# Will this change to a Trainium2 kernel pass its check?

The kernel runs 3 model parts in a row (persimmon, moonl, qwen317) on the 8 cores of one Trainium2 chip. It is written with Tile and Bass and kept as a source tree under src/, which a build step joins into one file. The check builds it, runs it in the instruction-level simulator with the race detector on, and compares the outputs with a reference. The source before the change passes.

## The change

~~~diff
--- a/src/common/consts.py
+++ b/src/common/consts.py
@@ -16,13 +16,21 @@
         self.eps = {eps: ctx.tile("eps", [P, 1], F32) for eps in (1e-5, 1e-6)}
     def first(self, ctx):
         nc = ctx.nc
-        nc.scalar.preload_act_table_set("natural_log_exp_and_others")
-        for eps, tile in self.eps.items():
-            nc.vector.memset(tile[:], eps)
+        rows = ctx.tile("vec_rows", [ROWS, P], BF)
+        self.at, n = {}, 0
+        for name, count in VECTORS:
+            small(ctx, rows[n : n + count, :], ctx.ins[name].rearrange("(k p) -> k p", p=P))
+            self.at[name] = n
+            n += count
         nc.gpsimd.memset(self.ident[:], 1.0)
         nc.gpsimd.affine_select(self.ident[:], self.ident[:], pattern=[[-1, P]], compare_op=ALU.is_equal,
                                 fill=0.0, base=0, channel_multiplier=1)
-        self._vectors(ctx)
+        for eps, tile in self.eps.items():
+            nc.vector.memset(tile[:], eps)
+        turned = ctx.mem.bank("vecT", [P, ROWS], BF, 7)
+        nc.tensor.transpose(turned[:], rows[:], self.ident[:ROWS, :ROWS])
+        nc.vector.tensor_copy(self.vec[:], turned[:])
+        nc.scalar.preload_act_table_set("natural_log_exp_and_others")
     def rest(self, ctx):
         nc = ctx.nc
         nc.vector.memset(self.ones[:], 1.0)
@@ -36,16 +44,6 @@
         nc.gpsimd.memset(self.pick_i[:], 0.0)
         for i in range(6):
             nc.gpsimd.tensor_copy(self.pick_i[:, i, OWN * i : OWN * i + OWN], self.pick[:])
-    def _vectors(self, ctx):
-        rows = ctx.tile("vec_rows", [ROWS, P], BF)
-        self.at, n = {}, 0
-        for name, count in VECTORS:
-            small(ctx, rows[n : n + count, :], ctx.ins[name].rearrange("(k p) -> k p", p=P))
-            self.at[name] = n
-            n += count
-        turned = ctx.mem.bank("vecT", [P, ROWS], BF, 7)
-        ctx.nc.tensor.transpose(turned[:], rows[:], self.ident[:ROWS, :ROWS])
-        ctx.nc.vector.tensor_copy(self.vec[:], turned[:])
     def col(self, name, k):
         n = self.at[name] + k
         return self.vec[:, n : n + 1]
--- a/src/common/exchange.py
+++ b/src/common/exchange.py
@@ -1,4 +1,6 @@
-from src.common.types import BF, GROUP, OWN
+from concourse import mybir
+from concourse.replica_groups import get_cc_xor_peer_info
+from src.common.types import BF, CORES, GROUP, OWN
 class Exchange:
     def __init__(self, ctx, outs, stream=None):
         self.ctx = ctx
@@ -24,9 +26,22 @@
     with Exchange(ctx, [out]) as ex:
         return ex.scatter(out, in_, pattern, **sizes)
 def publish(ctx, n, mine, tiles):
-    whole = ctx.nc.dram_tensor(f"whole_{n}", [tiles, 8, OWN, mine.shape[-1]], BF)
+    tc, nc = ctx.tc, ctx.nc
+    whole = nc.dram_tensor(f"whole_{n}", [tiles, CORES, OWN, mine.shape[-1]], BF)
     flat = whole[:, :, :, :].rearrange("i r j f -> (i r j) f")
-    with Exchange(ctx, [flat], stream="publish") as ex:
-        ex.gather(flat, mine, "R (i j) f -> S (i R j) f", j=OWN)
-    return ctx.nc.gpsimd.dma_start(out=ctx.outs[n][:, :], in_=flat)
+    with tc.collective(replica_groups=GROUP, shared_outs=[flat], sems=1, stream="publish") as cc:
+        (got,) = cc.sems
+        for arm in tc.SwitchCoreId([mybir.EngineType.Pool], n=128):
+            rank = arm.logical % CORES
+            own = whole[:, rank, :, :].rearrange("i j f -> (i j) f") if tiles == 1 else whole[:, rank, :, :]
+            if rank:
+                peer = get_cc_xor_peer_info(arm.logical, rank)
+                cc.remote_dma(own, mine, remote_sem=got, pid=peer.peer_pid, routing_id=peer.peer_routing_id,
+                              dma_engine_mask=peer.peer_dma_mask)
+            else:
+                total = sum(bin(get_cc_xor_peer_info(arm.logical + r, r).peer_dma_mask).count("1") for r in range(1, CORES))
+                cc.wait_entry_barrier(synchronizes=[flat])
+                nc.gpsimd.dma_start(out=own, in_=mine)
+                cc.wait_inc(got, total, acquire=[flat])
+                nc.gpsimd.dma_start(out=ctx.outs[n][:, :], in_=flat)
 
--- a/src/common/places.py
+++ b/src/common/places.py
@@ -20,7 +20,8 @@
     "w_up": (8, *(W + 88.5 + 8 * m for m in range(4))),
     "w_down": (8, W, W + 8, W + 16, W + 120.5),
     "h_all": (6, *(A + 6 * k for k in range(4))),
-    "x_ln": (4, A + 56.5), "n1": (4, A + 47), "h_own": (3, A + 51.5),
+    "x_ln": (4, A + 56.5), "n1": (4, A + 48), "h_own": (3, A + 52),
+    "h_in": (6, *(A + 24 + 6 * k for k in range(4))),
     "qkT": (6, A + 24), "v": (3, A + 30), "sq": (2, A + 33, A + 35), "qn": (2, A + 37, A + 39), "turned": (1, A + 41, A + 42),
     "tmp": (2, A + 43, A + 45), "p": (1.5, A + 47, A + 48.5, A + 50), "pT": (1.5, A + 51.5, A + 53, A + 54.5),
     "one": (1 / 32, *(A + 56 + i / 32 for i in range(16))), "mix_out": (3, A + 56.5), "mix_in": (3, A + 59.5),
@@ -43,7 +44,7 @@
     "m_part": (3, A + 55, A + 58), "m_arrived": (3, A, A + 3, A + 6, A + 16, A + 19), "m_y1": (3, W + 116),
 }
 QWEN = {
-    "k_past": (4, W + 106.5, W + 110.5), "v_past": (16, W),
+    "k_past": (4, W + 106.5, W + 110.5, W + 84, A + 10), "v_past": (16, W),
     "kT": (8, W + 16, A + 24), "q_w_qkv": (16, W + 60), "q_w_o": (8, W + 76),
     "q_y1": (3, W + 119), "q_x": (4, W + 24), "q_n": (4, W + 28), "q_part": (4, W + 32), "q_arrived": (4, W + 36), "q_y2": (4, W + 40),
     "q_sq": (2, W + 44), "q_h": (2, W + 46), "q_one": (0.125, W + 122), "q_u": (1, W + 122.25), "q_t": (1, W + 123.25),
--- a/src/common/stream.py
+++ b/src/common/stream.py
@@ -16,6 +16,6 @@
         for k in range(0, count, step or count):
             last = min(k + (step or count), count)
             self.load(tile[:, k:last, :], view[:, k:last, :])
-def small(ctx, out, in_):
-    return ctx.nc.gpsimd.dma_start(out=out, in_=in_)
+def small(ctx, out, in_, queue="scalar"):
+    return getattr(ctx.nc, queue).dma_start(out=out, in_=in_)
 
--- a/src/persimmon/attention.py
+++ b/src/persimmon/attention.py
@@ -5,7 +5,7 @@
 from src.persimmon import config as c
 from src.persimmon import heads, qkv
 from src.persimmon.ln1 import STEP
-BEHIND, AHEAD = 2, 2
+BEHIND, AHEAD = 2, 3
 def scores(ctx, plan, i, h, ring):
     nc, n = ctx.nc, 128 * (i + 1)
     pair, lo = h // 2, 64 * (h % 2)
@@ -45,7 +45,8 @@
             evac.copy(ctx, plan.v[:, project.i, :], project.v[:], on="act")
     turned = {}
     with ctx.tc.manual_schedule(engines={mybir.EngineType.PE}):
-        first = [qkv.Project(ctx, plan, i, *rings) for i, rings in enumerate(((ps_qk, ps_v), (Banks(ctx, "qk", [2]), Banks(ctx, "v", [3]))))]
+        more = [(Banks(ctx, "qk", [bank]), Banks(ctx, "v", [bank + 1])) for bank in (2, 4)]
+        first = [qkv.Project(ctx, plan, i, *rings) for i, rings in enumerate([(ps_qk, ps_v), *more])]
         for k in range(0, c.KT, STEP):
             for project in first:
                 for of_v in range(2):
--- a/src/persimmon/down.py
+++ b/src/persimmon/down.py
@@ -1,10 +1,12 @@
+from concourse import mybir
 from src.common import evac
 from src.common.arena import Banks
 from src.common.exchange import Exchange
 from src.common.types import ALU, BF, CORES, F32, OWN, P
 from src.persimmon import config as c
 CHUNKS = c.WIDTH // 512
-def chunk(ctx, plan, a, ring):
+MIDWAY = 3
+def chunk(ctx, plan, a, ring, midway):
     part = ctx.tile("part", [P, c.TILES, 512], BF)
     for i in range(c.TILES):
         y = ring.next([P, 512], F32)
@@ -12,6 +14,8 @@
             ctx.nc.tensor.matmul(y[:], plan.hid[:, k, i].rearrange("p r j -> p (r j)"), plan.w_down[a][:, k, :],
                                  start=k == 0, stop=k == c.HT - 1)
         evac.copy(ctx, part[:, i, :], y[:])
+        if i == MIDWAY:
+            midway()
     return part
 def collect(ctx, plan, a, ring):
     nc, n, cols = ctx.nc, c.MY_TOKENS, slice(512 * a, 512 * a + 512)
@@ -24,13 +28,13 @@
     plan.arrived = [ctx.tile("arrived", [P, c.TILES, 512], BF) for _ in range(CHUNKS)]
     plan.y = ctx.tile("y0", [c.MY_TOKENS, c.WIDTH], BF)
     ring, sums = Banks(ctx, "down", [0, 1, 2, 3]), Banks(ctx, "sum", [4, 5])
-    with Exchange(ctx, [t[:] for t in plan.arrived]) as ex:
+    def finish(a):
+        if a >= 0:
+            collect(ctx, plan, a, sums)
+            done(a)
+    with Exchange(ctx, [t[:] for t in plan.arrived]) as ex, ctx.tc.manual_schedule(engines={mybir.EngineType.PE}):
         for a in range(CHUNKS):
-            part = chunk(ctx, plan, a, ring)
+            part = chunk(ctx, plan, a, ring, lambda: finish(a - 1))
             ex.scatter(plan.arrived[a][:], part[:], "R (S j) i f -> S (R j) i f", j=OWN)
-            if a:
-                collect(ctx, plan, a - 1, sums)
-                done(a - 1)
-        collect(ctx, plan, CHUNKS - 1, sums)
-        done(CHUNKS - 1)
+    return lambda: finish(CHUNKS - 1)
 
--- a/src/persimmon/heads.py
+++ b/src/persimmon/heads.py
@@ -39,6 +39,6 @@
         nc.gpsimd.tensor_tensor(o4[:, a, :, 32:64], q4[:, a, :, 32:64], wide(plan.table, 32, 64)[:, a], ALU.mult)
         nc.vector.tensor_tensor(t[:, a, :, 0:16], q4[:, a, :, 16:32], wide(plan.swing, 0, 16)[:, a], ALU.mult)
         nc.vector.tensor_tensor(t[:, a, :, 16:32], q4[:, a, :, 0:16], wide(plan.swing, 16, 32)[:, a], ALU.mult)
-        nc.vector.tensor_tensor(o4[:, a, :, 0:32], u[:, a], t[:, a], ALU.add)
+        nc.gpsimd.tensor_tensor(o4[:, a, :, 0:32], u[:, a], t[:, a], ALU.add)
     return out
 
--- a/src/persimmon/ln1.py
+++ b/src/persimmon/ln1.py
@@ -14,7 +14,13 @@
     own, ring = ctx.tile("h_own", [P, c.KT, n], BF), Banks(ctx, "turn1", [6, 7])
     turn.with_gain(ctx, ring, rows, lambda k: own[:, k, :], "persimmon_g_a", "persimmon_b_a", step=STEP)
     plan.h = [ctx.tile("h_all", [P, STEP, CORES, n], BF) for _ in range(c.KT // STEP)]
-    with Exchange(ctx, [h[:] for h in plan.h]) as ex:
-        for k, h in enumerate(plan.h):
-            plan.h_arrived = ex.gather(h[:], own[:, STEP * k : STEP * k + STEP, :], "R p k t -> S p k R t")
+    arrived = [ctx.tile("h_in", [P, CORES, STEP * n], BF) for _ in plan.h]
+    with Exchange(ctx, [h[:] for h in arrived]) as ex:
+        for k, h in enumerate(arrived):
+            plan.h_arrived = ex.gather(h[:], own[:, STEP * k : STEP * k + STEP, :].rearrange("p k t -> p (k t)"))
+    for h, got in zip(plan.h, arrived):
+        by_feature = got[:].rearrange("p r (k t) -> p k r t", t=n)
+        for a in range(STEP):
+            engine = (nc.vector, nc.vector, nc.scalar, nc.gpsimd)[a]
+            (engine.copy if engine is nc.scalar else engine.tensor_copy)(h[:, a], by_feature[:, a])
 
--- a/src/persimmon/ln2.py
+++ b/src/persimmon/ln2.py
@@ -1,7 +1,7 @@
 from src.common import evac, norms, turn
 from src.common.arena import Banks
 from src.common.exchange import Exchange
-from src.common.types import ALU, BF, CORES, F32, P
+from src.common.types import ACT, ALU, BF, CORES, F32, P
 from src.persimmon import config as c
 STEP = 4
 def norm(ctx, plan):
@@ -11,9 +11,13 @@
     norms.moments(ctx, [y[:] for y in plan.x1_ps], n, per, mv)
     norms.inverse_root(ctx, st[:n, 26:27], mv[:, 1:2], c.EPS)
     rows, plan.x1 = ctx.tile("n2", [n, c.WIDTH], BF), ctx.tile("x1", [n, c.WIDTH], F32)
+    nc.vector.tensor_scalar(st[:n, 27:28], mv[:, 0:1], st[:n, 26:27], -1.0, ALU.mult, ALU.mult)
     for k, y in enumerate(plan.x1_ps):
         cols = slice(512 * k, 512 * k + 512)
-        nc.vector.tensor_scalar(rows[:, cols], y[:], mv[:, 0:1], st[:n, 26:27], ALU.subtract, ALU.mult)
+        if k % 2:
+            nc.scalar.activation(rows[:, cols], y[:], ACT.Identity, bias=st[:n, 27:28], scale=st[:n, 26:27])
+        else:
+            nc.vector.tensor_scalar(rows[:, cols], y[:], mv[:, 0:1], st[:n, 26:27], ALU.subtract, ALU.mult)
     for k, y in enumerate(plan.x1_ps):
         nc.scalar.copy(plan.x1[:, 512 * k : 512 * k + 512], y[:])
     return rows
--- a/src/qwen317/loads.py
+++ b/src/qwen317/loads.py
@@ -45,9 +45,9 @@
     raw = ctx.tile("q_raw", [c.ROWS, 4, c.HEAD], BF)
     for n, name in enumerate(("cos", "sin")):
         for half in range(2):
-            small(ctx, raw[:, n, 64 * half : 64 * half + 64], ctx.ins[f"qwen317_{name}"].broadcast_to([c.ROWS, 64]))
+            small(ctx, raw[:, n, 64 * half : 64 * half + 64], ctx.ins[f"qwen317_{name}"].broadcast_to([c.ROWS, 64]), "gpsimd")
     for n, name in enumerate(("g_qn", "g_kn")):
-        small(ctx, raw[:, 2 + n, :], ctx.ins[f"qwen317_{name}"].unsqueeze(0).broadcast_to([c.ROWS, c.HEAD]))
+        small(ctx, raw[:, 2 + n, :], ctx.ins[f"qwen317_{name}"].unsqueeze(0).broadcast_to([c.ROWS, c.HEAD]), "gpsimd")
     for n, factor in enumerate((c.SCALE, 1.0)):
         nc.vector.scalar_tensor_tensor(plan.table[:, n, 0, :], raw[:, 0, :], factor, raw[:, 2 + n, :], ALU.mult, ALU.mult)
         for half in range(2):
--- a/src/schedule.py
+++ b/src/schedule.py
@@ -39,21 +39,22 @@
     up.run(ctx, plan)
     m_loads.lift(ctx, after)
     m_loads.turn_lift(ctx, after)
-    down.run(ctx, plan, lambda a: moonl_begins(ctx, plan, after, a))
+    return down.run(ctx, plan, lambda a: moonl_begins(ctx, plan, after, a))
 def moonl_begins(ctx, before, plan, a):
     plan.y0 = before.y
     if a < latent.CHUNKS:
         latent.squares(ctx, plan, a)
     if a == latent.CHUNKS - 1:
         latent.norm(ctx, plan)
-def moonl(ctx, plan, after):
+def moonl(ctx, plan, after, finish_before):
     m_loads.o(ctx, plan)
     latent.project(ctx, plan)
     query.run(ctx, plan)
+    finish_before()
     ctx.stream.hold(plan.lat_arrived)
+    keys = [q_loads.keys(ctx, quarter) for quarter in range(4)]
     m_loads.mlp(ctx, plan)
     q_loads.weights(ctx, after)
-    keys = [q_loads.keys(ctx, quarter) for quarter in range(2)]
     latent.turn_all(ctx, plan)
     m_attention.run(ctx, plan)
     m_attention.lift(ctx, plan)
@@ -61,8 +62,6 @@
     ring = Banks(ctx, "kT", [2, 3])
     for quarter in range(4):
         q_loads.turn_keys(ctx, after, quarter, keys[quarter], ring)
-        if quarter < 2:
-            keys.append(q_loads.keys(ctx, quarter + 2))
     ctx.stream.hold(plan.hg_arrived)
     q_loads.values(ctx, after)
     q_loads.tables(ctx, after)
@@ -80,7 +79,7 @@
     out.run(ctx, plan)
 def run(ctx):
     first, second, third = Persimmon(), Moonl(), Qwen()
-    persimmon(ctx, first, second)
-    sums = moonl(ctx, second, third)
+    finish = persimmon(ctx, first, second)
+    sums = moonl(ctx, second, third, finish)
     qwen(ctx, second, third, sums)
 
~~~

## Review

Nothing has been printed yet beyond the change itself. The change moves tiles, queues, an exchange and the order of calls. Which offsets does the memory map in src/common/places.py give each tile, and which tiles lie over n1, h_own, h_in, and the new k_past slots?

~~~text
$ cat -n src/common/places.py | sed -n '1,53p'
1	SBUF_KB = 207.5
2	W, A = 16.5, 145.0
3	def _const(byte, size):
4	    return (size / 1024, byte / 1024)
5	CONST = {
6	    "ident": _const(0, 256), "mask": _const(256, 256), "ones": _const(512, 256), "pick": _const(768, 32),
7	    "vec": _const(800, 480), "eps": (32 / 1024, 1280 / 1024, 1312 / 1024), "own16": _const(1344, 32), "own": _const(1376, 192),
8	    "source": _const(1568, 64), "vec_rows": _const(1632, 256), "pick_i": _const(2848, 1152),
9	    "stats": (160 / 1024, *((1888 + 160 * i) / 1024 for i in range(6))),
10	    "rows": _const(4000, 4096),
11	    "x_own": _const(8096, 4096),
12	    "q_raw": _const(8096, 1024),
13	    "table": _const(12192, 3072), "swing": _const(15264, 1536),
14	    "m_turn_k": _const(12192, 512), "m_turn_q": _const(12704, 512), "m_cs": _const(13216, 256),
15	    "q_table": _const(13472, 2048), "of_batch": _const(15520, 1024),
16	}
17	PERSIMMON = {
18	    "w_qkv": (24, W),
19	    "w_o": (16, *(W + 24 + 16 * a for a in range(4))),
20	    "w_up": (8, *(W + 88.5 + 8 * m for m in range(4))),
21	    "w_down": (8, W, W + 8, W + 16, W + 120.5),
22	    "h_all": (6, *(A + 6 * k for k in range(4))),
23	    "x_ln": (4, A + 56.5), "n1": (4, A + 47), "h_own": (3, A + 51.5),
24	    "qkT": (6, A + 24), "v": (3, A + 30), "sq": (2, A + 33, A + 35), "qn": (2, A + 37, A + 39), "turned": (1, A + 41, A + 42),
25	    "tmp": (2, A + 43, A + 45), "p": (1.5, A + 47, A + 48.5, A + 50), "pT": (1.5, A + 51.5, A + 53, A + 54.5),
26	    "one": (1 / 32, *(A + 56 + i / 32 for i in range(16))), "mix_out": (3, A + 56.5), "mix_in": (3, A + 59.5),
27	    "cs": (0.5, A + 33), "gains": (0.5, A + 35),
28	    "x1": (8, A + 24), "n2": (4, A + 32), "h2": (3, A + 36), "h2_all": (6, *(A + 6 * k for k in range(4))),
29	    "hid": (12, A + 39), "relu": (1.5, A + 51, A + 52.5, A + 54), "y0": (4, A + 51),
30	    "part": (6, A + 56, A + 32), "arrived": (6, *(A + 6 * a for a in range(4))),
31	}
32	MOONL = {
33	    "m_w_q": (54, W + 24), "m_w_kv": (10.5, W + 78),
34	    "m_w_lift": (18, W + 88.5), "m_w_kT": (9, W + 106.5),
35	    "m_w_o": (12, W, W + 12, W + 116),
36	    "m_w_gu": (24, W + 24), "m_w_down": (12, W + 48),
37	    "m_n1": (3, A + 39), "m_h": (2, A + 42), "m_lat_own": (1, A + 44), "m_lat": (5, A), "m_latT": (5, A + 5),
38	    "m_qT": (2, A + 10), "m_rot": (1.5, A + 12), "m_t1": (3, A + 13.5), "m_t2": (3, A + 45), "m_rotT": (1, A + 48),
39	    "m_qL": (5.75, A + 32), "m_p": (1.25, A + 56, A + 57.25, A + 58.5), "m_pT": (2, A + 18, A + 20), "m_mixL": (5.75, A + 24),
40	    "m_mixT": (2, A + 30), "m_one": (1 / 32, *(A + 49 + i / 32 for i in range(16))), "m_sq": (1, A + 50),
41	    "m_x3": (6, A + 32), "m_n3": (3, A + 39), "m_h3": (2, A + 42), "m_h3_all": (5, *(W + 88.5 + 5 * k for k in range(3))),
42	    "m_hid": (5, A + 44), "m_th": (1.25, A + 10, A + 11.25), "m_gate": (1.25, A + 12.5, A + 13.75),
43	    "m_part": (3, A + 55, A + 58), "m_arrived": (3, A, A + 3, A + 6, A + 16, A + 19), "m_y1": (3, W + 116),
44	}
45	QWEN = {
46	    "k_past": (4, W + 106.5, W + 110.5), "v_past": (16, W),
47	    "kT": (8, W + 16, A + 24), "q_w_qkv": (16, W + 60), "q_w_o": (8, W + 76),
48	    "q_y1": (3, W + 119), "q_x": (4, W + 24), "q_n": (4, W + 28), "q_part": (4, W + 32), "q_arrived": (4, W + 36), "q_y2": (4, W + 40),
49	    "q_sq": (2, W + 44), "q_h": (2, W + 46), "q_one": (0.125, W + 122), "q_u": (1, W + 122.25), "q_t": (1, W + 123.25),
50	    "q_qkv": (0.75, W + 124.25), "q_qm": (1, W + 125), "q_p": (1, W + 126), "q_pT": (0.25, W + 127), "q_fresh": (0.0625, W + 127.25),
51	    "q_mix": (0.0625, W + 127.5),
52	}
53	PLACES = CONST | PERSIMMON | MOONL | QWEN
~~~

The map printed: h_in would take A+24 to A+48, over qkT, v, sq, cs, gains, qn, turned and tmp. In which order does src/schedule.py call the phases that use these places?

~~~text
$ cat -n src/schedule.py | sed -n '1,80p'
1	from src.common import exchange
2	from src.common.arena import Banks
3	from src.moonl import attention as m_attention
4	from src.moonl import config as m
5	from src.moonl import down as m_down
6	from src.moonl import latent
7	from src.moonl import loads as m_loads
8	from src.moonl import oproj as m_oproj
9	from src.moonl import query
10	from src.moonl import up as m_up
11	from src.moonl.plan import Plan as Moonl
12	from src.persimmon import attention, down, heads, ln1, ln2, loads, oproj, up
13	from src.persimmon import config as p
14	from src.persimmon.plan import Plan as Persimmon
15	from src.qwen317 import attention as q_attention
16	from src.qwen317 import heads as q_heads
17	from src.qwen317 import loads as q_loads
18	from src.qwen317 import out, take
19	from src.qwen317.plan import Plan as Qwen
20	def persimmon(ctx, plan, after):
21	    loads.ln_rows(ctx, plan)
22	    loads.qkv(ctx, plan)
23	    ctx.const.first(ctx)
24	    loads.biases(ctx, plan)
25	    ln1.run(ctx, plan)
26	    ctx.const.rest(ctx)
27	    heads.tables(ctx, plan)
28	    ctx.stream.hold(plan.h_arrived)
29	    loads.o(ctx, plan)
30	    loads.up(ctx, plan)
31	    loads.own_rows(ctx, plan)
32	    attention.run(ctx, plan)
33	    loads.down(ctx, plan)
34	    m_loads.tables(ctx, after, plan.pid)
35	    oproj.run(ctx, plan)
36	    ln2.run(ctx, plan)
37	    ctx.stream.hold(plan.hg_arrived)
38	    m_loads.q(ctx, after)
39	    up.run(ctx, plan)
40	    m_loads.lift(ctx, after)
41	    m_loads.turn_lift(ctx, after)
42	    down.run(ctx, plan, lambda a: moonl_begins(ctx, plan, after, a))
43	def moonl_begins(ctx, before, plan, a):
44	    plan.y0 = before.y
45	    if a < latent.CHUNKS:
46	        latent.squares(ctx, plan, a)
47	    if a == latent.CHUNKS - 1:
48	        latent.norm(ctx, plan)
49	def moonl(ctx, plan, after):
50	    m_loads.o(ctx, plan)
51	    latent.project(ctx, plan)
52	    query.run(ctx, plan)
53	    ctx.stream.hold(plan.lat_arrived)
54	    m_loads.mlp(ctx, plan)
55	    q_loads.weights(ctx, after)
56	    keys = [q_loads.keys(ctx, quarter) for quarter in range(2)]
57	    latent.turn_all(ctx, plan)
58	    m_attention.run(ctx, plan)
59	    m_attention.lift(ctx, plan)
60	    m_oproj.run(ctx, plan)
61	    ring = Banks(ctx, "kT", [2, 3])
62	    for quarter in range(4):
63	        q_loads.turn_keys(ctx, after, quarter, keys[quarter], ring)
64	        if quarter < 2:
65	            keys.append(q_loads.keys(ctx, quarter + 2))
66	    ctx.stream.hold(plan.hg_arrived)
67	    q_loads.values(ctx, after)
68	    q_loads.tables(ctx, after)
69	    m_up.run(ctx, plan)
70	    exchange.publish(ctx, 0, plan.y0[:], p.TILES)
71	    return m_down.run(ctx, plan)
72	def qwen(ctx, before, plan, sums):
73	    chunks = take.take(ctx, plan, before.y)
74	    m_down.collect(ctx, before, m_down.ORDER[1:], sums)
75	    take.norm(ctx, plan, chunks)
76	    ps = q_heads.project(ctx, plan)
77	    q_heads.norm_and_turn(ctx, plan, ps)
78	    exchange.publish(ctx, 1, before.y[:], m.TILES)
79	    q_attention.run(ctx, plan)
80	    out.run(ctx, plan)
~~~

In the schedule, the change pulls q_loads.keys before m_loads.mlp and puts finish_before after query.run. In src/moonl/latent.py, what do squares and norm write, now that they are entered midway in a down chunk, and what does project write, which moonl still calls?

~~~text
$ cat -n src/moonl/latent.py | sed -n '1,41p'
1	from src.common import evac, exchange, norms, rotary, turn
2	from src.common.arena import Banks
3	from src.common.types import ACT, AX, BF, F32, OWN, P
4	from src.moonl import config as c
5	CHUNKS = c.WIDTH // 512
6	def squares(ctx, plan, a):
7	    n = c.MY_TOKENS
8	    if a == 0:
9	        plan.one = ctx.tile("m_one", [P, 8], F32)
10	    sq = ctx.tile("m_sq", [n, 512], BF)
11	    ctx.nc.scalar.activation(sq[:], plan.y0[:n, 512 * a : 512 * a + 512], ACT.Square, accum_out=plan.one[:n, a : a + 1])
12	def norm(ctx, plan):
13	    nc, n, one = ctx.nc, c.MY_TOKENS, plan.one
14	    nc.vector.reduce_sum(one[:n, 3:4], one[:n, 0:CHUNKS], axis=AX.X)
15	    norms.inverse_root(ctx, one[:n, 4:5], one[:n, 3:4], c.EPS, 1.0 / c.WIDTH)
16	    rows = ctx.tile("m_n1", [n, c.WIDTH], BF)
17	    nc.vector.tensor_scalar_mul(rows[:], plan.y0[:n, : c.WIDTH], one[:n, 4:5])
18	    plan.h = ctx.tile("m_h", [P, c.KT, n], BF)
19	    turn.with_gain(ctx, Banks(ctx, "m_turn", [6, 7]), rows, lambda k: plan.h[:, k, :], "moonl_g_a")
20	def project(ctx, plan):
21	    nc, n, one = ctx.nc, c.MY_TOKENS, ctx.tile("m_one", [P, 8], F32)
22	    ps = Banks(ctx, "m_kv", [0]).next([n, c.LAT + c.ROT], F32)
23	    for k in range(c.KT):
24	        nc.tensor.matmul(ps[:], plan.h[:, k, :], plan.w_kv[:, k, :], start=k == 0, stop=k == c.KT - 1)
25	    sq = ctx.tile("m_sq", [n, 512], BF)
26	    nc.scalar.activation(sq[:, : c.LAT], ps[:, : c.LAT], ACT.Square, accum_out=one[:n, 0:1])
27	    norms.inverse_root(ctx, one[:n, 1:2], one[:n, 0:1], c.EPS, 1.0 / c.LAT)
28	    own = ctx.tile("m_lat_own", [n, 512], BF)
29	    plan.t1, plan.t2 = ctx.tile("m_t1", [n, c.HEADS, c.ROT], F32), ctx.tile("m_t2", [n, c.HEADS, c.ROT], F32)
30	    rotary.turn(ctx, [own[:, lo : lo + 64].unsqueeze(1) for lo in (384, 448)], ps[:, c.LAT :].unsqueeze(1), plan.turn_k,
31	                plan.t1[:, 0:1, :], plan.t2[:, 0:1, :])
32	    nc.vector.tensor_scalar_mul(own[:, : c.LAT], ps[:, : c.LAT], one[:n, 1:2])
33	    plan.lat = ctx.tile("m_lat", [P, c.TILES, 512], BF)
34	    plan.lat_arrived = exchange.gather(ctx, plan.lat[:], own[:], "R (i j) f -> S (R j) i f", j=OWN)
35	def turn_all(ctx, plan):
36	    plan.latT, ring = ctx.tile("m_latT", [P, c.LT + 1, c.TOKENS], BF), Banks(ctx, "m_latT", [6, 7])
37	    for k in range(c.LT + 1):
38	        ps = ring.next([P, c.TOKENS], BF)
39	        for i in range(c.TILES):
40	            ctx.nc.tensor.transpose(ps[:, 128 * i : 128 * i + 128], plan.lat[:, i, 128 * k : 128 * k + 128], ctx.const.ident[:])
41	        evac.copy(ctx, plan.latT[:, k, :], ps[:], ctx.const.col("moonl_g_c", k) if k < c.LT else None)
~~~

Open hazards: hid at A+39 under early moonl tiles, m_qT and m_rot under k_past at A+10, arrived kept past query.run. What does the old src/persimmon/down.py read from hid and arrived, and on which banks?

~~~text
$ cat -n src/persimmon/down.py | sed -n '1,35p'
1	from src.common import evac
2	from src.common.arena import Banks
3	from src.common.exchange import Exchange
4	from src.common.types import ALU, BF, CORES, F32, OWN, P
5	from src.persimmon import config as c
6	CHUNKS = c.WIDTH // 512
7	def chunk(ctx, plan, a, ring):
8	    part = ctx.tile("part", [P, c.TILES, 512], BF)
9	    for i in range(c.TILES):
10	        y = ring.next([P, 512], F32)
11	        for k in range(c.HT):
12	            ctx.nc.tensor.matmul(y[:], plan.hid[:, k, i].rearrange("p r j -> p (r j)"), plan.w_down[a][:, k, :],
13	                                 start=k == 0, stop=k == c.HT - 1)
14	        evac.copy(ctx, part[:, i, :], y[:])
15	    return part
16	def collect(ctx, plan, a, ring):
17	    nc, n, cols = ctx.nc, c.MY_TOKENS, slice(512 * a, 512 * a + 512)
18	    y = ring.next([n, 512], F32)
19	    nc.tensor.matmul(y[:], ctx.const.ones[64:65, :n], plan.rows[64:65, cols], start=True, stop=False)
20	    for i in range(c.TILES):
21	        nc.tensor.matmul(y[:], ctx.const.pick_i[:, i, :], plan.arrived[a][:, i, :], start=False, stop=i == c.TILES - 1)
22	    nc.vector.tensor_tensor(plan.y[:, cols], y[:], plan.x1[:, cols], ALU.add)
23	def run(ctx, plan, done):
24	    plan.arrived = [ctx.tile("arrived", [P, c.TILES, 512], BF) for _ in range(CHUNKS)]
25	    plan.y = ctx.tile("y0", [c.MY_TOKENS, c.WIDTH], BF)
26	    ring, sums = Banks(ctx, "down", [0, 1, 2, 3]), Banks(ctx, "sum", [4, 5])
27	    with Exchange(ctx, [t[:] for t in plan.arrived]) as ex:
28	        for a in range(CHUNKS):
29	            part = chunk(ctx, plan, a, ring)
30	            ex.scatter(plan.arrived[a][:], part[:], "R (S j) i f -> S (R j) i f", j=OWN)
31	            if a:
32	                collect(ctx, plan, a - 1, sums)
33	                done(a - 1)
34	        collect(ctx, plan, CHUNKS - 1, sums)
35	        done(CHUNKS - 1)
~~~

The two files around the delayed collect are printed. Which values do the configs give for TILES, WIDTH, HT, CHUNKS and MY_TOKENS, from which tile sizes follow?

~~~text
$ grep -rnE '^[A-Z_, ]+ = ' src
src/qwen317/config.py:1:BATCH, WIDTH, HEAD, PAST, HEADS_A_KEY = 16, 2048, 128, 512, 2
src/qwen317/config.py:2:SHARED_COLS = 512
src/qwen317/config.py:3:EPS = 1e-6
src/qwen317/config.py:4:SCALE = 0.088388348
src/qwen317/config.py:5:KT = WIDTH // 128
src/qwen317/config.py:6:ST = PAST // 128
src/qwen317/config.py:7:ROWS = HEADS_A_KEY * BATCH
src/qwen317/config.py:8:SOURCE = 7
src/qwen317/config.py:9:EIGHT = ("core_a", "core_b", "hbm")
src/qwen317/config.py:10:SHARDS = {
src/moonl/latent.py:5:CHUNKS = c.WIDTH // 512
src/moonl/down.py:6:ORDER = (4, 0, 1, 2, 3)
src/moonl/config.py:2:TOKENS, WIDTH, HEADS, NOPE, ROT, LAT, HIDDEN = 640, 1536, 12, 128, 64, 384, 4096
src/moonl/config.py:3:HEAD_Q = NOPE + ROT
src/moonl/config.py:4:EPS = 1e-6
src/moonl/config.py:5:SCALE = 0.093819419
src/moonl/config.py:6:TILES = TOKENS // 128
src/moonl/config.py:7:KT = WIDTH // 128
src/moonl/config.py:8:LT = LAT // 128
src/moonl/config.py:9:PAIRS = HEADS // 2
src/moonl/config.py:10:MY_TOKENS = TILES * OWN
src/moonl/config.py:11:ROWS = PAIRS * OWN
src/moonl/config.py:12:MY_HIDDEN = HIDDEN // CORES
src/moonl/config.py:13:HT = MY_HIDDEN // 128
src/moonl/config.py:14:EIGHT = ("core_a", "core_b", "hbm")
src/moonl/config.py:15:SHARDS = {"moonl_w_gate": (None, EIGHT), "moonl_w_up": (None, EIGHT), "moonl_w_down": (EIGHT, None)}
src/moonl/attention.py:6:ORDER = (4, 3, 2, 1, 0)
src/moonl/attention.py:7:BEHIND = 2
src/moonl/oproj.py:6:STEP = 4
src/common/arena.py:3:KB = 1024
src/common/arena.py:4:BANK = 2 * KB
src/common/arena.py:5:SIZE = {"bfloat16": 2, "float32": 4}
src/common/order.py:2:_SYNC = mybir.DependencyInfo(mybir.DependencyClass.Sync, mybir.DependencyReason.DATA)
src/common/consts.py:3:VECTORS = [
src/common/consts.py:7:ROWS = sum(n for _, n in VECTORS)
src/common/places.py:1:SBUF_KB = 207.5
src/common/places.py:2:W, A = 16.5, 145.0
src/common/places.py:5:CONST = {
src/common/places.py:17:PERSIMMON = {
src/common/places.py:32:MOONL = {
(75 lines in all)
~~~

Four slots of k_past are asked for after query.run, behind finish_before and the hold on lat_arrived. In src/moonl/query.py, which tiles at A+10 to A+14 does the query phase leave alive, and which banks does it use ahead of the delayed collect?

~~~text
$ cat -n src/moonl/query.py | sed -n '1,45p'
1	from src.common import evac, rotary
2	from src.common.arena import Banks
3	from src.common.types import BF, F32, P
4	from src.moonl import config as c
5	def plain(ctx, plan):
6	    nc, n = ctx.nc, c.MY_TOKENS
7	    plan.qT, ring = ctx.tile("m_qT", [P, c.HEADS, n], BF), Banks(ctx, "m_q", [4, 5])
8	    for lo in (0, 6):
9	        ps = ring.next([P, 6, n], F32)
10	        for h in range(6):
11	            for k in range(c.KT):
12	                nc.tensor.matmul(ps[:, h, :], plan.w_q[:, k, lo + h, : c.NOPE], plan.h[:, k, :], start=k == 0, stop=k == c.KT - 1)
13	        evac.copy(ctx, plan.qT[:, lo : lo + 6, :], ps[:])
14	def rotated(ctx, plan):
15	    nc, n = ctx.nc, c.MY_TOKENS
16	    rot, ring = ctx.tile("m_rot", [n, c.HEADS, c.ROT], BF), Banks(ctx, "m_rot", [1, 2])
17	    for lo, hi in ((0, 8), (8, 12)):
18	        ps = ring.next([n, hi - lo, c.ROT], F32)
19	        for k in range(c.KT):
20	            nc.tensor.matmul(ps[:], plan.h[:, k, :], plan.w_q[:, k, lo:hi, c.NOPE :], start=k == 0, stop=k == c.KT - 1)
21	        rotary.turn(ctx, [rot[:, lo:hi, :]], ps[:], plan.turn_q, plan.t1[:, lo:hi, :], plan.t2[:, lo:hi, :])
22	    return rot
23	def turn_rotated(ctx, plan, rot):
24	    n = c.MY_TOKENS
25	    plan.rotT = ctx.tile("m_rotT", [P, c.TILES, c.PAIRS, 16], BF)
26	    ps = Banks(ctx, "m_rotT", [3]).next([P, c.PAIRS, n], BF)
27	    for a in range(c.PAIRS):
28	        ctx.nc.tensor.transpose(ps[:, a, :], rot[:, 2 * a : 2 * a + 2, :].rearrange("p h e -> p (h e)"), ctx.const.ident[:n, :n])
29	    evac.copy(ctx, plan.rotT[:].rearrange("p i a j -> p a i j"), ps[:].rearrange("p a (i j) -> p a i j", j=16))
30	def lift(ctx, plan):
31	    nc, n = ctx.nc, c.MY_TOKENS
32	    plan.qL, ring = ctx.tile("m_qL", [P, c.LT, c.TILES, 2, c.PAIRS, 16], BF), Banks(ctx, "m_qL", [0, 1, 2, 4, 5])
33	    for k in range(c.LT):
34	        for par in range(2):
35	            ps = ring.next([P, c.PAIRS, n], F32)
36	            for a in range(c.PAIRS):
37	                h = 2 * a + par
38	                nc.tensor.matmul(ps[:, a, :], plan.w_kT[:, h, 128 * k : 128 * k + 128], plan.qT[:, h, :], start=True, stop=True)
39	            ps4 = ps[:].rearrange("p a (i j) -> p a i j", j=16)
40	            evac.copy(ctx, plan.qL[:, k, :, par].rearrange("p i a j -> p a i j"), ps4, c.SCALE)
41	def run(ctx, plan):
42	    rot = rotated(ctx, plan)
43	    plain(ctx, plan)
44	    turn_rotated(ctx, plan, rot)
45	    lift(ctx, plan)
~~~

latent.py showed norm making m_n1, which places.py puts at A+39; schedule.py calls norm at done(2), which the change moves into chunk 3; query.py showed m_qT and m_rot read in query. What sizes does src/persimmon/config.py give hid, and which TILES, from which the meaning of MIDWAY follows?

~~~text
$ cat -n src/persimmon/config.py | sed -n '1,19p'
1	from src.common.types import CORES, OWN
2	TOKENS, WIDTH, HEADS, HEAD, HIDDEN = 768, 2048, 32, 64, 8192
3	ROT = 16
4	EPS = 1e-5
5	SCALE = 0.125
6	TILES = TOKENS // 128
7	KT = WIDTH // 128
8	MY_HEADS = HEADS // CORES
9	PAIRS = MY_HEADS // 2
10	MY_COLS = MY_HEADS * HEAD
11	MY_TOKENS = TILES * OWN
12	MY_HIDDEN = HIDDEN // CORES
13	HT = MY_HIDDEN // 128
14	EIGHT = ("core_a", "core_b", "hbm")
15	SHARDS = {
16	    "persimmon_w_q": (None, EIGHT), "persimmon_w_k": (None, EIGHT), "persimmon_w_v": (None, EIGHT),
17	    "persimmon_b_q": (EIGHT,), "persimmon_b_k": (EIGHT,), "persimmon_b_v": (EIGHT,),
18	    "persimmon_w_up": (None, EIGHT), "persimmon_b_up": (EIGHT,), "persimmon_w_down": (EIGHT, None),
19	}
~~~

The config is printed. In src/persimmon/up.py, with which shape is hid allocated, and so which bytes from A+39 on are still read by the down matmuls?

~~~text
$ cat -n src/persimmon/up.py | sed -n '1,28p'
1	from src.common.arena import Banks
2	from src.common.types import ACT, ALU, BF, CORES, F32, OWN, P
3	from src.persimmon import config as c
4	from src.persimmon.ln2 import STEP
5	GROUPS = ((0, 1, 2), (3,), (4,), (5,), (6,), (7,))
6	def finish(ctx, plan, m, half, y):
7	    n = c.MY_TOKENS
8	    r = ctx.tile("relu", [P, 4, n], F32)
9	    ctx.nc.scalar.activation(r[:], y[:], ACT.Relu, bias=ctx.const.col("persimmon_b_up", m), scale=1.0)
10	    out = plan.hid[:, m, :, 4 * half : 4 * half + 4, :].rearrange("p i r j -> p r i j")
11	    r4 = r[:].rearrange("p r (i j) -> p r i j", j=OWN)
12	    for a in range(4):
13	        ctx.nc.vector.tensor_tensor(out[:, a], r4[:, a], r4[:, a], ALU.mult)
14	def run(ctx, plan):
15	    nc, n = ctx.nc, c.MY_TOKENS
16	    plan.hid = ctx.tile("hid", [P, c.HT, c.TILES, CORES, OWN], BF)
17	    ring = Banks(ctx, "up", [0, 1, 2, 3, 4, 5])
18	    for group in GROUPS:
19	        ys = {(m, half): ring.next([P, 4, n], F32) for m in group for half in range(2)}
20	        for chunk, h in enumerate(plan.hg):
21	            h4 = h[:].rearrange("p r (k t) -> p r k t", t=n)
22	            for (m, half), y in ys.items():
23	                for k in range(STEP):
24	                    kt = STEP * chunk + k
25	                    w = plan.w_up[m // 2][:, kt, 128 * (m % 2) : 128 * (m % 2) + 128]
26	                    nc.tensor.matmul(y[:], w, h4[:, 4 * half : 4 * half + 4, k, :], start=kt == 0, stop=kt == c.KT - 1)
27	        for (m, half), y in ys.items():
28	            finish(ctx, plan, m, half, y)
~~~

hid has 8*6*8*16 bf16 elements per partition, 12288 bytes, so A+39 to A+51 is full and chunk 3 still reads it at i=4 and 5. What do the docs say of manual_schedule, of offset and of release?

~~~text
$ grep -rnE 'manual_schedule|offset=|overlap|last (use|read|access)' docs
(library or docs, not printed)
~~~

Does with_gain in src/common/turn.py, called by latent.norm on the tile m_n1, place transposes on the PE queue?

~~~text
$ cat -n src/common/turn.py | sed -n '1,18p'
1	from src.common import evac
2	from src.common.types import BF, P
3	def blocks(ctx, ps, rows, first, count):
4	    n = rows.shape[0]
5	    for a in range(count):
6	        k = 128 * (first + a)
7	        ctx.nc.tensor.transpose(ps[:, a, :], rows[:, k : k + 128], ctx.const.ident[:n, :n])
8	def with_gain(ctx, ring, rows, put, gain, bias=None, step=4, count=None):
9	    n, count = rows.shape[0], count or rows.shape[-1] // 128
10	    for k in range(0, count, step):
11	        ps = ring.next([P, step, n], BF)
12	        blocks(ctx, ps, rows, k, step)
13	        for a in range(step):
14	            g = ctx.const.col(gain, k + a)
15	            if bias is None:
16	                evac.copy(ctx, put(k + a), ps[:, a, :], g)
17	            else:
18	                evac.affine(ctx, put(k + a), ps[:, a, :], g, ctx.const.col(bias, k + a))
~~~

The docs grep pointed to docs/trainium-docs/programming-models/02-tile.md lines 48 and 184: overlapping offsets get waits, and a manual region keeps the written order on its engines. What exactly does the first write of a tile over a live one wait for?

~~~text
$ cat -n docs/trainium-docs/programming-models/02-tile.md | sed -n '44,74p'
(library or docs, not printed)
~~~

Lines 44 to 74 of 02-tile.md have been read. Which warning do lines 180 onward of 02-tile.md give about cycles between the written order of an engine and the waits for a tile slot?

~~~text
$ cat -n docs/trainium-docs/programming-models/02-tile.md | sed -n '178,215p'
(library or docs, not printed)
~~~

02-tile.md lines 48 and 206 settle it: where tiles are placed with offset=, a tile is not first written until those written before it on its bytes are used for the last time, and in a manual region the compile stops where an instruction needs a slot that nothing but a later one of its own engine gives back. The weightiest risk is the written PE order in down.run against the bytes of hid. Does the build stop on that cycle?

## Verdict

1. The change puts the loop of src/persimmon/down.py under manual_schedule for PE and calls finish(a-1) inside chunk a, after i == 3.
2. TILES is 768/128 = 6, so the matmuls of i = 4 and 5, which read hid, are written after finish. In chunk 3, finish(2) runs done(2). latent.CHUNKS is 1536/512 = 3, so moonl_begins calls latent.norm there.
3. norm writes m_n1 at A+39, 3 KB, and with_gain transposes it on PE. hid has 8*6*8*16*2 = 12288 bytes from A+39. 02-tile.md line 48 makes the first write of m_n1 wait for the last use of hid. norm also reads m_one at A+49, which squares fills along with m_sq at A+50; both lie inside hid.
4. Before, norm followed the matmuls of chunk 3, and no manual region fixed PE in down.run. Now the transposes stand ahead of matmuls 4 and 5 on PE, and those matmuls free hid. That written order cannot run.
5. Closed: m_qT and m_rot are read in query.py before k_past takes A+10; arrived[3] at A+18 and x1 at A+24 meet no tile of latent.project or query; h_in ends at A+48, where n1 starts.
6. Open: shapes and ordering inside publish, and the rings behind AHEAD 3. They weigh less than the cycle of step 4.

Forecast: deadlock.

## The check

~~~text
tile_stack_persimmon_moonl_qwen317.py: 42 modules, 1285 lines
E   concourse.bass_interp.DeadlockException: Deadlock detected!
E   Tile m_w_o_2118 (needed by I-2119, InstDMACopy from src/common/stream.py:9) is waiting for a slot of tag 'm_w_o_341' of pool 'arena' (bufs=1); live tiles on the bytes of that tag's free slots: w_down_1181.
E   Tile m_sq_1908 (needed by I-1909, InstActivation from src/moonl/latent.py:11) is waiting for a slot of tag 'm_sq_313' of pool 'arena' (bufs=1); live tiles on the bytes of that tag's free slots: hid_1365.
E   Tile m_one_1907 (needed by I-1909, InstActivation from src/moonl/latent.py:11) is waiting for a slot of tag 'm_one_312' of pool 'arena' (bufs=1); live tiles on the bytes of that tag's free slots: hid_1365.
E   If tiles on the same bytes must be live at the same time, give one of them other bytes, for example with offset= or a larger ring window.
Core 0 deadlocked waiting for tile slot m_w_o_2118 (space=SB, bytes=1572864, tag=Some("m_w_o_341_arena_95")) in I-2119
Core 0 deadlocked waiting for tile slot m_sq_1908 (space=SB, bytes=131072, tag=Some("m_sq_313_arena_95")) in I-1909
Core 0 deadlocked waiting for tile slot m_one_1907 (space=SB, bytes=4096, tag=Some("m_one_312_arena_95")) in I-1909
(cores stuck: [0]; every core's waits and its program are in check.log)
1 failed
~~~

## Finding the cause

The build stopped on tile slots: m_sq and m_one wait for the bytes of hid, and m_w_o waits for the bytes of a w_down tile. This answers that the cycle fires. Does the kernel pass when only collect stays midway, and done follows the whole chunk?

The scheduler names m_one and m_sq (src/moonl/latent.py:11) waiting for the bytes of hid, and m_w_o waiting for w_down. In src/persimmon/down.py the change calls finish(a - 1) after i == MIDWAY = 3 of TILES = 6, in a region that fixes the written order on PE. In chunk 3, finish(2) calls done(2), hence latent.norm, whose with_gain transposes stand ahead of the matmuls of i = 4 and 5. Those matmuls are the last readers of hid (A+39 to A+51) and of w_down[3]. The transposes need m_n1 at A+39, computed from m_one at A+49, which squares fills together with m_sq at A+50, so all wait for hid. The line that sets it off is the lambda passing finish(a - 1) to chunk.

~~~diff
--- a/src/persimmon/down.py
+++ b/src/persimmon/down.py
@@ -34,7 +34,9 @@
             done(a)
     with Exchange(ctx, [t[:] for t in plan.arrived]) as ex, ctx.tc.manual_schedule(engines={mybir.EngineType.PE}):
         for a in range(CHUNKS):
-            part = chunk(ctx, plan, a, ring, lambda: finish(a - 1))
+            part = chunk(ctx, plan, a, ring, lambda: collect(ctx, plan, a - 1, sums) if a else None)
             ex.scatter(plan.arrived[a][:], part[:], "R (S j) i f -> S (R j) i f", j=OWN)
+            if a:
+                done(a - 1)
     return lambda: finish(CHUNKS - 1)
 
~~~

The build likely gets past down.run, since the transposes of latent.norm then follow the last matmuls on hid in the written PE order. The collect stays midway and the last finish stays after query.run. The check likely passes, with publish as the main remaining doubt.

~~~text
tile_stack_persimmon_moonl_qwen317.py: 42 modules, 1287 lines
Relative error of output 0 in the simulator: 3.797e-03
Relative error of output 1 in the simulator: 5.227e-03
Relative error of output 2 in the simulator: 5.070e-03
1 passed
~~~

The fix was run again with one part left out at a time (lines of the changed kernel):
- src/persimmon/down.py:37: needed; without it: E   concourse.bass_interp.DeadlockException: Deadlock detected!
- src/persimmon/down.py:39: needed; without it: E   AttributeError: 'moonl_plan__Plan' object has no attribute 'h'

## Why

In src/persimmon/down.py the change put the chunk loop in a manual_schedule region for PE and called finish(a - 1) after i == 3. In chunk 3 this reached latent.norm, so its PE transposes were written before the matmuls of i = 4 and 5, which read hid. Those transposes need m_n1, computed from m_one; both lie on hid's bytes. The build stopped with m_one and m_sq waiting for hid, and m_w_o for a w_down tile. With collect left midway and done moved behind the scatter, the check passed; with the early finish call put back, it deadlocked again. No run tried the early call without the region.

Deadlock came where norm's transposes preceded hid's last matmuls in a PE-ordered region; both passing versions wrote them after those matmuls.

Read before the verdict: src/common/places.py:1-53, src/schedule.py:1-80, src/moonl/latent.py:1-41, src/persimmon/down.py:1-35, src/moonl/query.py:1-45, src/persimmon/config.py:1-19, src/persimmon/up.py:1-28, src/common/turn.py:1-18, docs/trainium-docs/programming-models/02-tile.md:44-74, docs/trainium-docs/programming-models/02-tile.md:178-215.
